# Will this change to a Trainium2 kernel pass its check?

The kernel runs 4 model parts in a row (deberta, vae, musicgen, opt350) on the 8 cores of one Trainium2 chip. It is written with Tile and Bass and kept as a source tree under src/, which a build step joins into one file. The check builds it, runs it in the instruction-level simulator with the race detector on, and compares the outputs with a reference. The source before the change passes.

## The change

~~~diff
--- a/src/common/arena.py
+++ b/src/common/arena.py
@@ -2,7 +2,7 @@
 from concourse import mybir
 import concourse.bass as bass
 from src.common.kit import F32, P
-LIMIT = 206 * 1024
+LIMIT = 207 * 1024
 ALIGN = 64
 @dataclass
 class Buf:
@@ -18,23 +18,29 @@
         for d in self.shape:
             n *= d
         return -(-n // ALIGN) * ALIGN
-def plan(bufs, stages):
-    at = {s: i for i, s in enumerate(stages)}
-    placed = []
-    for b in sorted(bufs, key=lambda b: (-b.bytes() * b.copies, at[b.first])):
+def _first_fit(bufs, at):
+    placed, offsets = [], {}
+    for b in bufs:
         lo, hi, need = at[b.first], at[b.last], b.bytes() * b.copies
         assert lo <= hi, b.name
-        busy = sorted((o.offset, o.offset + o.bytes() * o.copies) for o in placed if at[o.first] <= hi and at[o.last] >= lo)
+        busy = sorted((offsets[o.name], offsets[o.name] + o.bytes() * o.copies) for o in placed if at[o.first] <= hi and at[o.last] >= lo)
         off = 0
         for s, e in busy:
             if off + need <= s:
                 break
             off = max(off, e)
-        b.offset = off
+        offsets[b.name] = off
         placed.append(b)
-    top = max(b.offset + b.bytes() * b.copies for b in placed)
+    return max(offsets[b.name] + b.bytes() * b.copies for b in bufs), offsets
+def plan(bufs, stages):
+    at = {s: i for i, s in enumerate(stages)}
+    size, span = (lambda b: b.bytes() * b.copies), (lambda b: at[b.last] - at[b.first])
+    keys = [lambda b: (-size(b), at[b.first]), lambda b: (-span(b), -size(b)), lambda b: -size(b) * (1 + span(b)), lambda b: (at[b.first], -size(b))]
+    top, offsets = min((_first_fit(sorted(bufs, key=k), at) for k in keys), key=lambda r: r[0])
     assert top <= LIMIT, f"SBUF plan needs {top} bytes of {LIMIT}"
-    return {b.name: b for b in placed}
+    for b in bufs:
+        b.offset = offsets[b.name]
+    return {b.name: b for b in bufs}
 class Arena:
     def __init__(self, tc, sb_pool, ps_pool, table):
         self.tc, self.sb_pool, self.ps_pool, self.table = tc, sb_pool, ps_pool, table
--- a/src/common/exchange.py
+++ b/src/common/exchange.py
@@ -7,6 +7,13 @@
     _broadcast(kit, dst, src, repeat=pattern)
 def scatter(kit, dst, src, pattern):
     _broadcast(kit, dst, src, rearrange=pattern)
+def gather_each(kit, parts):
+    with kit.tc.collective(replica_groups=GROUP, shared_outs=[d for d, _, _ in parts], sems=len(parts)) as cc:
+        incs = [
+            cc.remote_dma_broadcast_einops(dst, src, remote_sem=sem, repeat=pattern) for sem, (dst, src, pattern) in zip(cc.sems, parts)
+        ]
+        for sem, inc, (dst, _, _) in zip(cc.sems, incs, parts):
+            cc.wait_inc(sem, inc, acquire=[dst])
 def _broadcast(kit, dst, src, **how):
     with kit.tc.collective(replica_groups=GROUP, shared_outs=[dst], sems=1) as cc:
         (sem,) = cc.sems
--- a/src/common/norms.py
+++ b/src/common/norms.py
@@ -1,23 +1,29 @@
-from src.common.kit import ACT, ALU, BF16, P
-def columns(kit, v, vb, mean, rstd, out, gain, bias, eps, bank):
+from src.common import order
+from src.common.kit import ACT, ALU, P
+def columns(kit, v, vb, sq, mean, rstd, out, gain, bias, eps, banks):
     nc = kit.nc
     _, tiles, cols = v.shape
     size = tiles * P
-    nc.vector.tensor_copy(vb, v)
-    ps = kit.bank(bank, [P, cols], name="ln")
+    ps = kit.bank(banks[0], [P, cols], name="ln")
     for k in range(tiles):
+        nc.scalar.copy(vb[:, k, :], v[:, k, :])
         nc.tensor.matmul(ps[:], kit.ones[:], vb[:, k, :], start=k == 0, stop=k == tiles - 1)
     nc.vector.tensor_scalar_mul(mean, ps[:], 1.0 / size)
-    nc.vector.tensor_sub(v, v, mean.unsqueeze(1).to_broadcast([P, tiles, cols]))
-    nc.scalar.activation(vb, v, ACT.Square)
-    ps = kit.bank(bank, [P, cols], name="ln")
+    ps = kit.bank(banks[1], [P, cols], name="ln")
     for k in range(tiles):
-        nc.tensor.matmul(ps[:], kit.ones[:], vb[:, k, :], start=k == 0, stop=k == tiles - 1)
-    nc.scalar.activation(rstd, ps[:], ACT.Ln, bias=kit.eps[:, eps : eps + 1], scale=1.0 / size)
-    nc.scalar.activation(rstd, rstd, ACT.Exp, scale=-0.5)
+        nc.vector.tensor_sub(v[:, k, :], v[:, k, :], mean)
+        nc.scalar.activation(sq[:, k, :], v[:, k, :], ACT.Square)
+        nc.tensor.matmul(ps[:], kit.ones[:], sq[:, k, :], start=k == 0, stop=k == tiles - 1)
+    ln_exp(kit, rstd, ps[:], 1.0 / size, eps)
     for k in range(tiles):
         nc.vector.scalar_tensor_tensor(v[:, k, :], v[:, k, :], gain(k), rstd, ALU.mult, ALU.mult)
         nc.scalar.add(out[:, k, :], v[:, k, :], bias(k))
+def ln_exp(kit, out, x, scale, eps):
+    a = kit.nc.scalar
+    load = a.preload_act_table_set("natural_log_exp_and_others")
+    ln = a.activation(out, x, ACT.Ln, bias=kit.eps[:, eps : eps + 1], scale=scale)
+    order.behind(kit, ln, load, "table")
+    a.activation(out, out, ACT.Exp, scale=-0.5)
 def rows(kit, x, out, st, eps, minus_half):
     nc = kit.nc
     width = x.shape[1]
--- a/src/common/stream.py
+++ b/src/common/stream.py
@@ -12,7 +12,7 @@
     return Load(buf, lambda ins: [((slice(0, 1), slice(None)), ins[name][:].rearrange("(a c) -> a c", a=1))])
 class Stream:
     def __init__(self, kit, loads):
-        self.kit, self.todo = kit, list(loads)
+        self.kit, self.todo, self.last = kit, list(loads), None
     def issue(self, upto, gate=None):
         kit = self.kit
         keys = [l.key for l in self.todo]
@@ -22,6 +22,7 @@
             for at, src in load.parts(kit.ins):
                 dma = kit.nc.sync.dma_start(out=t[at], in_=src)
                 order.after(kit, dma, gate, "stream gate")
-                gate = None
+                order.behind(kit, dma, self.last, "stream order")
+                gate, self.last = None, dma
         self.todo = self.todo[n:]
 
--- a/src/deberta/attention.py
+++ b/src/deberta/attention.py
@@ -52,6 +52,9 @@
                 out, kit.state["d_V"][:, b, 64 * h : 64 * h + 64], self.turned[u % 2][:, b, :], start=b == 0, stop=b == KB - 1
             )
         ev.mark("pv", last)
+    def keep_warm(self, n):
+        for _ in range(n):
+            self.kit.nc.tensor.matmul(self.score[0][:, 0:512], self.kit.ones[:], self.kit.filler[:], start=True, stop=True)
     def divide(self, u):
         v, ev, st, prob = self.kit.nc.vector, self.ev, self.st[u % 4], self.prob[u % 3]
         ev.wait(v, "exp", u + 1)
@@ -94,6 +97,8 @@
             for f, u in ((self.divide, k - 2), (self.move_scores, k), (self.move_low, k - 2)):
                 at(u) and f(u)
             at(k - 3) and ends(k - 3) and self.put(k - 3)
+            if k == N + 2:
+                self.keep_warm(26)
             for f, u in ((self.exp, k - 1), (self.move_high, k - 2)):
                 at(u) and f(u)
     def tiles(self):
@@ -106,7 +111,7 @@
         }
 def run(kit):
     kit.state["d_send"] = kit.sb("d_send")
-    kit.nc.gpsimd.memset(kit.state["d_send"][64:128, :, 1, :], 0.0)
+    kit.nc.vector.memset(kit.state["d_send"][64:128, :, 1, :], 0.0)
     p, done = Pipeline(kit), {}
     with kit.tc.tile_critical(name="d_attention", done=done):
         p.run()
--- a/src/deberta/ffn.py
+++ b/src/deberta/ffn.py
@@ -3,10 +3,10 @@
 from src.common.matmul import accumulate
 from src.deberta.config import COLS, EPS, FT, KT
 from src.deberta.plan import VECS
-def layer_norm(kit, v, out, gain, bias, bank):
-    scratch = [kit.sb(n) for n in ("d_vb", "d_mean", "d_rstd")]
+def layer_norm(kit, v, out, gain, bias, banks):
+    scratch = [kit.sb(n) for n in ("d_vb", "d_sq", "d_mean", "d_rstd")]
     norms.columns(
-        kit, v[:], *(s[:] for s in scratch), out[:], lambda k: VECS.column(kit, gain, k), lambda k: VECS.column(kit, bias, k), EPS, bank
+        kit, v[:], *(s[:] for s in scratch), out[:], lambda k: VECS.column(kit, gain, k), lambda k: VECS.column(kit, bias, k), EPS, banks
     )
 def project(kit):
     nc = kit.nc
@@ -19,7 +19,7 @@
         pairs += [(wo[0:64, g, 1, 128 * f : 128 * f + 128], rhs[0:64, g, 1]) for g in range(4)]
         last = accumulate(nc, ps[:], pairs)
         nc.vector.scalar_tensor_tensor(v[:, f, :], ps[:], VECS.column(kit, "o", f), xoT[:, f, :], ALU.add, ALU.add)
-    layer_norm(kit, v, x1, "g_a", "b_a", 4)
+    layer_norm(kit, v, x1, "g_a", "b_a", (4, 5))
     kit.state["d_x1"] = x1
     return last
 def run(kit):
@@ -41,6 +41,6 @@
     v, yT = kit.sb("d_v"), kit.sb("d_yT")
     for f in range(KT):
         nc.vector.scalar_tensor_tensor(v[:, f, :], acc[f // 3][:, f % 3, :], VECS.column(kit, "down", f), x1[:, f, :], ALU.add, ALU.add)
-    layer_norm(kit, v, yT, "g_m", "b_m", 6)
+    layer_norm(kit, v, yT, "g_m", "b_m", (6, 7))
     kit.state["d_yT"] = yT
 
--- a/src/deberta/output.py
+++ b/src/deberta/output.py
@@ -1,4 +1,4 @@
-from src.common import exchange
+from src.common import exchange, order
 from src.common.kit import BF16
 from src.deberta.config import KT
 def rows(kit):
@@ -10,7 +10,8 @@
         ps = kit.bank(6, [128, 3, 128], BF16, "yT")
         for j in range(3):
             for hf in range(2):
-                nc.tensor.transpose(ps[64 * hf : 64 * hf + 64, j, :], cols[:, 3 * half + j, hf, 0:64], kit.ident[:])
+                t = nc.tensor.transpose(ps[64 * hf : 64 * hf + 64, j, :], cols[:, 3 * half + j, hf, 0:64], kit.ident[:])
+                order.behind(kit, t, kit.marks["v_mix"], "output late")
         nc.scalar.copy(y[:, at], ps[:].rearrange("p a b -> p (a b)"))
         ps = kit.bank(7, [128, 2, 3, 128], BF16, "ysT")
         for j in range(3):
--- a/src/deberta/plan.py
+++ b/src/deberta/plan.py
@@ -33,6 +33,7 @@
         Buf("d_down", (FT, D), BF16, "d_load", "d_ffn"),
         Buf("d_v", (KT, COLS), F32, "d_mix", "d_out"),
         Buf("d_vb", (KT, COLS), BF16, "d_mix", "d_out"),
+        Buf("d_sq", (KT, COLS), BF16, "d_mix", "d_out"),
         Buf("d_mean", (COLS,), F32, "d_mix", "d_out"),
         Buf("d_rstd", (COLS,), F32, "d_mix", "d_out"),
         Buf("d_x1", (KT, COLS), BF16, "d_mix", "d_out"),
--- a/src/musicgen/attention.py
+++ b/src/musicgen/attention.py
@@ -83,12 +83,12 @@
     accumulate(kit.nc, ps[:], ((hT[:, k, :], st["m_wv"][:, k, :]) for k in range(KT)))
     kit.nc.scalar.copy(v[:], ps[:])
     mixes = attend(kit, 0, qT, kT, v, st["m_mask"][:])
+    x = project(kit, 0, mixes, st["m_wo"], x, True)
     between[0]()
-    x = project(kit, 0, mixes, st["m_wo"], x, True)
     hT = norm_T(kit, 1, x, 1024, "g_c", "b_c")
     qT = kit.sb("m_qT")
     heads(kit, st["m_wcq"], hT, 2, qT, 0.125)
     mixes = attend(kit, 1, qT, st["m_ckT"], st["m_cv"], None)
+    st["m_x"] = project(kit, 1, mixes, st["m_wco"], x, False)
     between[1]()
-    st["m_x"] = project(kit, 1, mixes, st["m_wco"], x, False)
 
--- a/src/musicgen/load.py
+++ b/src/musicgen/load.py
@@ -1,3 +1,4 @@
+from src.common import order
 from src.common.consts import diagonal
 from src.common.kit import ALU, BF16
 from src.common.matmul import accumulate
@@ -19,7 +20,8 @@
     nc, mem = kit.nc, kit.state["m_mem"]
     ps = kit.bank(6, [128, MT, 128], BF16, "memT")
     for k in range(MT):
-        nc.tensor.transpose(ps[:, k, :], mem[:, 128 * k : 128 * k + 128], kit.ident[:])
+        t = nc.tensor.transpose(ps[:, k, :], mem[:, 128 * k : 128 * k + 128], kit.ident[:])
+        order.behind(kit, t, kit.marks["v_mix"], "memory late")
     memT = kit.sb("m_memT")
     nc.vector.tensor_copy(memT[:], ps[:])
     ckT, cv = kit.sb("m_ckT"), kit.sb("m_cv")
--- a/src/opt350/attention.py
+++ b/src/opt350/attention.py
@@ -55,8 +55,8 @@
 def layer_norm(kit, i, v, out, gain, bias):
     scratch = kit.sb("o_ln", copy=i)
     norms.columns(
-        kit, v[:], kit.sb("o_vb", copy=i)[:], scratch[:, 0, :], scratch[:, 1, :], out[:],
-        lambda k: VECS.column(kit, gain, k), lambda k: VECS.column(kit, bias, k), EPS, 7,
+        kit, v[:], kit.sb("o_vb", copy=i)[:], kit.sb("o_sq", copy=i)[:], scratch[:, 0, :], scratch[:, 1, :], out[:],
+        lambda k: VECS.column(kit, gain, k), lambda k: VECS.column(kit, bias, k), EPS, (6, 7),
     )
 def run(kit):
     nc, st = kit.nc, kit.state
--- a/src/opt350/load.py
+++ b/src/opt350/load.py
@@ -1,3 +1,4 @@
+from src.common import order
 from src.common.consts import diagonal
 from src.common.kit import BF16
 from src.common.stream import Load, row, tiles
@@ -27,6 +28,7 @@
     for i in range(3):
         ps = kit.bank(6 + i % 2, [128, 8, 128], BF16, "kT")
         for j in range(8):
-            nc.tensor.transpose(ps[:, j, :], K[:, 8 * i + j, :], kit.ident[:])
+            t = nc.tensor.transpose(ps[:, j, :], K[:, 8 * i + j, :], kit.ident[:])
+            order.behind(kit, t, kit.marks["m_mix0"], "keys late")
         (nc.scalar.copy if i % 2 else nc.vector.tensor_copy)(KTt[:, 8 * i : 8 * i + 8, 0:128], ps[:])
 
--- a/src/opt350/plan.py
+++ b/src/opt350/plan.py
@@ -28,6 +28,7 @@
         Buf("o_mixes", (8, B), BF16, "o_attn", "o_attn"),
         Buf("o_v", cols, F32, "o_attn", "end", copies=2),
         Buf("o_vb", cols, BF16, "o_attn", "end", copies=2),
+        Buf("o_sq", cols, BF16, "o_attn", "end", copies=2),
         Buf("o_ln", (2, B), F32, "o_attn", "end", copies=2),
         Buf("o_x1", cols, BF16, "o_attn", "end"),
         Buf("o_hf", (FT, B), F32, "o_attn", "end"),
--- a/src/vae/attention.py
+++ b/src/vae/attention.py
@@ -17,21 +17,23 @@
     sq = kit.state["v_bias"][:, 1, :]
     nc.vector.tensor_scalar_mul(sq, VECS.span(kit, "b_q", KT), SCALE)
     spread = lambda v: v.unsqueeze(2).to_broadcast([128, KT, 128])
-    kv, qT = kit.sb("v_kv"), kit.sb("v_qT")
-    out = {}
-    for i, w in enumerate(("v_wk", "v_wq")):
-        ps = kit.bank(2 + i, [128, KT, 128], name="qk")
+    kT, v, qT = kit.sb("v_kv", copy=0), kit.sb("v_kv", copy=1), kit.sb("v_qT")
+    split = lambda t: t[:].rearrange("p (k c) -> p k c", k=KT)
+    def features(w, bank):
+        ps = kit.bank(bank, [128, KT, 128], name="qk")
         for f in range(KT):
             accumulate(nc, ps[:, f, :], ((kit.state[w][:, k, 128 * f : 128 * f + 128], h[:, k, :]) for k in range(KT)))
-        out[w] = ps
+        return ps
+    ps = features("v_wk", 2)
+    nc.vector.tensor_add(split(kT), ps[:], spread(VECS.span(kit, "b_k", KT)))
     ps = kit.bank(4, [128, C], name="v")
     accumulate(nc, ps[:], ((h[:, k, :], kit.state["v_wv"][:, k, :]) for k in range(KT)))
-    nc.vector.tensor_add(kv[:, 0, :].rearrange("p (k c) -> p k c", k=KT), out["v_wk"][:], spread(VECS.span(kit, "b_k", KT)))
-    nc.scalar.copy(kv[:, 1, :], ps[:])
-    kvs = kit.sb("v_kvs")
-    exchange.gather(kit, kvs[:], kv[:], "R p i c -> S p R i c")
-    nc.vector.scalar_tensor_tensor(qT[:], out["v_wq"][:], SCALE, spread(sq), ALU.mult, ALU.add)
-    kit.state.update(v_qT=qT, v_kvs=kvs)
+    nc.scalar.copy(v[:], ps[:])
+    ks, vs = kit.sb("v_kvs", copy=0), kit.sb("v_kvs", copy=1)
+    exchange.gather_each(kit, [(ks[:], kT[:], "R p c -> S p R c"), (vs[:], v[:], "R p c -> S p R c")])
+    ps = features("v_wq", 3)
+    nc.vector.scalar_tensor_tensor(qT[:], ps[:], SCALE, spread(sq), ALU.mult, ALU.add)
+    kit.state.update(v_qT=qT, v_ks=ks, v_vs=vs)
 def turn_x2(kit):
     nc, x2 = kit.nc, kit.state["v_x2"]
     ps = kit.bank(5, [128, C], F32, "x2n")
@@ -40,10 +42,10 @@
     x2n = kit.state["v_x2n"] = kit.sb("v_x2n")
     nc.scalar.copy(x2n[:], ps[:])
 def attend(kit):
-    nc, qT, kvs = kit.nc, kit.state["v_qT"], kit.state["v_kvs"]
+    nc, qT, ks, vs = kit.nc, kit.state["v_qT"], kit.state["v_ks"], kit.state["v_vs"]
     s = kit.bank(0, [128, POS], name="s")
     for r in (0, 4):
-        last = accumulate(nc, s[:, 128 * r : 128 * r + 512], ((qT[:, f, :], kvs[:, r : r + 4, 0, 128 * f : 128 * f + 128]) for f in range(KT)))
+        last = accumulate(nc, s[:, 128 * r : 128 * r + 512], ((qT[:, f, :], ks[:, r : r + 4, 128 * f : 128 * f + 128]) for f in range(KT)))
     kit.mark("v_kvs", last)
     prob, st = kit.sb("v_P"), kit.sb("v_st")
     softmax.rows(kit, s[:], prob[:], st, nc.vector)
@@ -55,7 +57,8 @@
     nc.scalar.copy(PT[:, 4:8, :], ps[:, 4:8, :])
     o = kit.bank(3, [128, KT, 128], name="mix")
     for f in range(KT):
-        accumulate(nc, o[:, f, :], ((kvs[:, r, 1, 128 * f : 128 * f + 128], PT[:, r, :]) for r in range(8)))
+        last = accumulate(nc, o[:, f, :], ((vs[:, r, 128 * f : 128 * f + 128], PT[:, r, :]) for r in range(8)))
+    kit.mark("v_mix", last)
     mixT = kit.sb("v_mixT")
     nc.vector.tensor_add(mixT[:], o[:], VECS.span(kit, "b_v", KT).unsqueeze(2).to_broadcast([128, KT, 128]))
     ps = kit.bank(4, [128, C], name="wo")
--- a/src/vae/plan.py
+++ b/src/vae/plan.py
@@ -29,8 +29,8 @@
         Buf("v_h", (KT, 128), BF16, "v_qkv", "v_qkv"),
         Buf("v_bias", (4, KT), F32, "v_c1", "v_qkv"),
         Buf("v_qT", (KT, 128), BF16, "v_qkv", "v_attn"),
-        Buf("v_kv", (2, C), BF16, "v_qkv", "v_attn"),
-        Buf("v_kvs", (8, 2, C), BF16, "v_qkv", "v_attn"),
+        Buf("v_kv", (C,), BF16, "v_qkv", "v_attn", copies=2),
+        Buf("v_kvs", (8, C), BF16, "v_qkv", "v_attn", copies=2),
         Buf("v_P", (POS,), BF16, "v_attn", "v_attn"),
         Buf("v_PT", (8, 128), BF16, "v_attn", "v_attn"),
         Buf("v_st", (4,), F32, "v_attn", "v_attn"),
~~~

## Review

The diff changes the SBUF planner, Stream ordering, norms and the exchange, adds the mark v_mix and orders transposes behind the marks v_mix and m_mix0. Which files exist in src, so that the main order of the stages can be opened?

~~~text
$ wc -l src/*
    1 src/NAME
  206 src/build.py
   56 src/common/arena.py
   28 src/common/consts.py
   14 src/common/events.py
   34 src/common/exchange.py
   39 src/common/groupnorm.py
   28 src/common/kit.py
    5 src/common/matmul.py
   30 src/common/norms.py
   10 src/common/order.py
    8 src/common/softmax.py
   26 src/common/stream.py
   34 src/common/vectors.py
    9 src/common/warm.py
  115 src/deberta/attention.py
   17 src/deberta/config.py
   45 src/deberta/ffn.py
   10 src/deberta/layer.py
   50 src/deberta/load.py
   34 src/deberta/output.py
   45 src/deberta/plan.py
   47 src/deberta/qkv.py
    6 src/main.py
   93 src/musicgen/attention.py
    7 src/musicgen/config.py
   28 src/musicgen/ffn.py
    8 src/musicgen/layer.py
   32 src/musicgen/load.py
   41 src/musicgen/plan.py
   73 src/opt350/attention.py
   10 src/opt350/config.py
   34 src/opt350/ffn.py
   31 src/opt350/load.py
   39 src/opt350/plan.py
   39 src/schedule.py
   65 src/vae/attention.py
    5 src/vae/config.py
   75 src/vae/conv.py
   15 src/vae/layer.py
   30 src/vae/load.py
   40 src/vae/plan.py
 1562 total
~~~

The listing named the files. What order does src/schedule.py give, and where do the load functions run?

~~~text
$ cat -n src/schedule.py | sed -n '1,39p'
1	from src.common import arena, consts, stream
2	from src.deberta import config as d_config, layer as d_layer, load as d_load, output as d_output, plan as d_plan
3	from src.musicgen import config as m_config, layer as m_layer, load as m_load, plan as m_plan
4	from src.opt350 import attention as o_attention, config as o_config, ffn as o_ffn, load as o_load, plan as o_plan
5	from src.vae import config as v_config, layer as v_layer, load as v_load, plan as v_plan
6	STAGES = [
7	    "d_load", "d_qkv", "d_attn", "d_mix", "d_ffn", "d_out", "v_c1", "v_c2", "v_qkv", "v_attn", "v_out",
8	    "m_self", "m_cross", "m_ffn", "o_qkv", "o_attn", "end",
9	]
10	def shard_spec():
11	    return {**d_config.SHARDS, **v_config.SHARDS, **m_config.SHARDS, **o_config.SHARDS}
12	def run(kit):
13	    bufs = consts.bufs(STAGES[0], STAGES[-1]) + d_plan.bufs() + v_plan.bufs() + m_plan.bufs() + o_plan.bufs()
14	    table = arena.plan(bufs, STAGES)
15	    sb_pool, ps_pool = arena.pools(kit.tc)
16	    with sb_pool as sb, ps_pool as ps:
17	        kit.arena = arena.Arena(kit.tc, sb, ps, table)
18	        consts.build(kit)
19	        loads = d_load.LOADS + v_load.LOADS + m_load.LOADS + o_load.LOADS
20	        kit.stream = stream.Stream(kit, loads)
21	        d_layer.run(kit, lambda: constants(kit))
22	        v_layer.run(kit)
23	        kit.stream.issue("o_V", gate=kit.marks["v_kvs"])
24	        m_layer.hand_over(kit)
25	        m_load.memory(kit)
26	        d_output.rows(kit)
27	        m_layer.run(kit, [lambda: between_self_and_cross(kit), lambda: v_layer.store(kit)])
28	        o_attention.run(kit)
29	        o_ffn.run(kit)
30	def constants(kit):
31	    for vecs in (v_plan.VECS, m_plan.VECS, o_plan.VECS):
32	        vecs.load(kit, kit.nc.gpsimd, 7)
33	    v_load.constants(kit)
34	    m_load.constants(kit)
35	    o_load.constants(kit)
36	def between_self_and_cross(kit):
37	    o_load.turn_keys(kit)
38	    kit.stream.issue("o_down", gate=kit.marks["m_in"])
39	    d_output.run(kit)
~~~

src/schedule.py lines 24 to 27 run m_load.memory and d_output.rows after v_layer.run, and lines 36 to 39 run turn_keys, the stream and d_output.run. How does src/common/arena.py place the tiles, release them and hand out banks?

~~~text
$ cat -n src/common/arena.py | sed -n '1,56p'
1	from dataclasses import dataclass
2	from concourse import mybir
3	import concourse.bass as bass
4	from src.common.kit import F32, P
5	LIMIT = 206 * 1024
6	ALIGN = 64
7	@dataclass
8	class Buf:
9	    name: str
10	    shape: tuple
11	    dtype: object
12	    first: str
13	    last: str
14	    copies: int = 1
15	    offset: int = -1
16	    def bytes(self):
17	        n = mybir.dt.size(self.dtype)
18	        for d in self.shape:
19	            n *= d
20	        return -(-n // ALIGN) * ALIGN
21	def plan(bufs, stages):
22	    at = {s: i for i, s in enumerate(stages)}
23	    placed = []
24	    for b in sorted(bufs, key=lambda b: (-b.bytes() * b.copies, at[b.first])):
25	        lo, hi, need = at[b.first], at[b.last], b.bytes() * b.copies
26	        assert lo <= hi, b.name
27	        busy = sorted((o.offset, o.offset + o.bytes() * o.copies) for o in placed if at[o.first] <= hi and at[o.last] >= lo)
28	        off = 0
29	        for s, e in busy:
30	            if off + need <= s:
31	                break
32	            off = max(off, e)
33	        b.offset = off
34	        placed.append(b)
35	    top = max(b.offset + b.bytes() * b.copies for b in placed)
36	    assert top <= LIMIT, f"SBUF plan needs {top} bytes of {LIMIT}"
37	    return {b.name: b for b in placed}
38	class Arena:
39	    def __init__(self, tc, sb_pool, ps_pool, table):
40	        self.tc, self.sb_pool, self.ps_pool, self.table = tc, sb_pool, ps_pool, table
41	        self.count = 0
42	    def sb(self, name, copy=0, shape=None, dtype=None):
43	        b = self.table[name]
44	        assert copy < b.copies
45	        self.count += 1
46	        return self.sb_pool.tile(
47	            [P, *(shape or b.shape)], dtype or b.dtype, name=f"{name}_{self.count}", offset=b.offset + copy * b.bytes()
48	        )
49	    def bank(self, first, shape, dtype=F32, name="ps"):
50	        self.count += 1
51	        return self.ps_pool.tile(list(shape), dtype, name=f"{name}_{self.count}", offset=first * 2048)
52	def pools(tc):
53	    return (
54	        tc.tile_pool(name="sb", bufs=1),
55	        tc.tile_pool(name="ps", bufs=1, space=bass.MemoryType.PSUM),
56	    )
~~~

src/common/arena.py lines 42 to 51 place tiles at fixed offsets, and the plan now chooses among four placements under 207 KiB. Which Buf lines, shapes, stages and copies exist in src, and which copies lie in a buffer whose stage interval could be too short?

~~~text
$ grep -rnE 'Buf\(' src
src/opt350/plan.py:10:        *(Buf("o_w" + n, (KT, 128), BF16, "v_attn", "o_qkv") for n in ("q", "k", "v")),
src/opt350/plan.py:11:        Buf("o_wo", (KT, D), BF16, "v_attn", "o_attn"),
src/opt350/plan.py:12:        Buf("o_up", (KT, FF), BF16, "v_attn", "end"),
src/opt350/plan.py:13:        Buf("o_down", (FT, D), BF16, "v_attn", "end"),
src/opt350/plan.py:14:        Buf("o_bv", (128,), BF16, "v_attn", "o_qkv"),
src/opt350/plan.py:15:        Buf("o_K", (B, 128), BF16, "v_attn", "m_cross"),
src/opt350/plan.py:16:        Buf("o_V", (B, 128), BF16, "v_attn", "o_attn"),
src/opt350/plan.py:17:        Buf("o_KT", (B, 129), BF16, "m_self", "o_attn"),
src/opt350/plan.py:18:        Buf("o_Q", (B, 64), BF16, "d_load", "o_attn"),
src/opt350/plan.py:19:        Buf("o_vs", (128,), BF16, "d_load", "o_attn"),
src/opt350/plan.py:20:        Buf("o_diag", (B, 2), BF16, "d_load", "o_attn"),
src/opt350/plan.py:21:        Buf("o_new", (B, 2), BF16, "o_attn", "o_attn"),
src/opt350/plan.py:22:        Buf("o_xT", cols, BF16, "o_qkv", "end"),
src/opt350/plan.py:23:        Buf("o_P", (129,), BF16, "o_attn", "o_attn"),
src/opt350/plan.py:24:        Buf("o_PT", (64,), BF16, "o_attn", "o_attn"),
src/opt350/plan.py:25:        Buf("o_st", (4,), F32, "o_attn", "o_attn"),
src/opt350/plan.py:26:        Buf("o_pn", (1,), F32, "o_attn", "o_attn"),
src/opt350/plan.py:27:        Buf("o_mixT", (B,), BF16, "o_attn", "o_attn"),
src/opt350/plan.py:28:        Buf("o_mixes", (8, B), BF16, "o_attn", "o_attn"),
src/opt350/plan.py:29:        Buf("o_v", cols, F32, "o_attn", "end", copies=2),
src/opt350/plan.py:30:        Buf("o_vb", cols, BF16, "o_attn", "end", copies=2),
src/opt350/plan.py:31:        Buf("o_ln", (2, B), F32, "o_attn", "end", copies=2),
src/opt350/plan.py:32:        Buf("o_x1", cols, BF16, "o_attn", "end"),
src/opt350/plan.py:33:        Buf("o_hf", (FT, B), F32, "o_attn", "end"),
src/opt350/plan.py:34:        Buf("o_hid", (FT, B), BF16, "o_attn", "end"),
src/opt350/plan.py:35:        Buf("o_part", cols, F32, "o_attn", "end"),
src/opt350/plan.py:36:        Buf("o_parts", (8, *cols), F32, "o_attn", "end"),
src/opt350/plan.py:37:        Buf("o_y3T", cols, BF16, "end", "end"),
src/opt350/plan.py:38:        Buf("o_y3", (D,), BF16, "end", "end"),
src/deberta/plan.py:14:        Buf("d_xn", (D,), BF16, "d_load", "d_qkv", copies=KB),
src/deberta/plan.py:15:        Buf("d_xT", (KT, S), BF16, "d_load", "d_qkv"),
src/deberta/plan.py:16:        Buf("d_wq", (KT, 256), BF16, "d_load", "d_qkv"),
src/deberta/plan.py:17:        Buf("d_wk", (KT, 256), BF16, "d_load", "d_qkv"),
src/deberta/plan.py:18:        Buf("d_wv", (KT, 192), BF16, "d_load", "d_qkv"),
src/deberta/plan.py:19:        Buf("d_T", (H, T_COLS), BF16, "d_load", "d_attn"),
src/deberta/plan.py:20:        Buf("d_xo", (2, D), BF16, "d_load", "d_attn"),
src/deberta/plan.py:21:        Buf("d_xoT", (KT, COLS), BF16, "d_load", "d_mix"),
src/deberta/plan.py:22:        Buf("d_QT", (2, 640), BF16, "d_qkv", "d_attn"),
src/deberta/plan.py:23:        Buf("d_KT", (2, S), BF16, "d_qkv", "d_attn"),
src/deberta/plan.py:24:        Buf("d_V", (KB, 192), BF16, "d_qkv", "d_attn"),
(130 lines in all)
~~~

The Buf search cut off after 40 of 130 lines, so the vae plan is missing. What stages and sizes does src/vae/plan.py give to v_kv, v_kvs and the tiles near them?

~~~text
$ cat -n src/vae/plan.py | sed -n '1,40p'
1	from src.common.arena import Buf
2	from src.common.kit import BF16, F32
3	from src.common.vectors import Pack, whole
4	from src.vae.config import C, KT, POS
5	VECS = Pack("v_vecs", "d_load", "v_out", [whole(k, "vae_" + k, KT) for k in (
6	    "g_r1", "b_r1", "b_c1c", "time", "g_r2", "b_r2", "b_c2c", "g_at", "b_at", "b_q", "b_k", "b_v")])
7	def bufs():
8	    sq = (KT, C)
9	    return VECS.bufs() + [
10	        Buf("v_c1", (3, *sq), BF16, "d_attn", "v_c1"),
11	        Buf("v_c2", (3, *sq), BF16, "d_attn", "v_c2"),
12	        Buf("v_wq", sq, BF16, "d_attn", "v_qkv"),
13	        Buf("v_wk", sq, BF16, "d_attn", "v_qkv"),
14	        Buf("v_wv", sq, BF16, "d_attn", "v_qkv"),
15	        Buf("v_wo", sq, BF16, "d_attn", "v_out"),
16	        Buf("v_bo", (C,), BF16, "d_attn", "v_out"),
17	        Buf("v_mask", (18,), F32, "d_load", "v_c2"),
18	        Buf("v_group", (128,), F32, "d_load", "v_qkv"),
19	        Buf("v_mhalf", (KT,), F32, "d_load", "v_qkv"),
20	        Buf("v_xT", (KT, 128), BF16, "d_ffn", "v_qkv"),
21	        Buf("v_ex", (KT, 4), F32, "v_c1", "v_qkv", copies=3),
22	        Buf("v_all", (8, KT, 4), F32, "v_c1", "v_qkv", copies=3),
23	        Buf("v_gn", (136,), F32, "v_c1", "v_qkv", copies=3),
24	        Buf("v_stat", (KT, 6), F32, "v_c1", "v_qkv", copies=3),
25	        Buf("v_ends", (2, KT), F32, "v_c1", "v_c2"),
26	        Buf("v_wide", (KT, 130), BF16, "v_c1", "v_c2", copies=2),
27	        Buf("v_x2", (KT, 128), F32, "v_c2", "v_out"),
28	        Buf("v_x2n", (C,), F32, "v_c2", "v_out"),
29	        Buf("v_h", (KT, 128), BF16, "v_qkv", "v_qkv"),
30	        Buf("v_bias", (4, KT), F32, "v_c1", "v_qkv"),
31	        Buf("v_qT", (KT, 128), BF16, "v_qkv", "v_attn"),
32	        Buf("v_kv", (2, C), BF16, "v_qkv", "v_attn"),
33	        Buf("v_kvs", (8, 2, C), BF16, "v_qkv", "v_attn"),
34	        Buf("v_P", (POS,), BF16, "v_attn", "v_attn"),
35	        Buf("v_PT", (8, 128), BF16, "v_attn", "v_attn"),
36	        Buf("v_st", (4,), F32, "v_attn", "v_attn"),
37	        Buf("v_mixT", (KT, 128), BF16, "v_attn", "v_out"),
38	        Buf("v_y1", (C,), BF16, "v_out", "end"),
39	        Buf("v_land", (8, C), BF16, "v_out", "end"),
40	    ]
~~~

vae/plan.py was shown. Which intervals does src/musicgen/plan.py declare for m_x, m_mem, m_memT and the weights that the new placement moves?

~~~text
$ cat -n src/musicgen/plan.py | sed -n '1,41p'
1	from src.common.arena import Buf
2	from src.common.kit import BF16, F32
3	from src.common.vectors import Pack, whole
4	from src.musicgen.config import D, FT, KT, MEM, MT
5	VECS = Pack("m_vecs", "d_load", "m_ffn", [whole(k, "musicgen_" + k, KT) for k in ("g_a", "b_a", "g_c", "b_c", "g_m", "b_m")])
6	def bufs():
7	    return VECS.bufs() + [
8	        *(Buf("m_w" + n, (KT, 128), BF16, "d_ffn", "m_self") for n in ("q", "k", "v")),
9	        Buf("m_wo", (KT, D), BF16, "d_ffn", "m_self"),
10	        Buf("m_wcq", (KT, 128), BF16, "d_ffn", "m_cross"),
11	        Buf("m_wck", (MT, 128), BF16, "d_ffn", "m_cross"),
12	        Buf("m_wcv", (MT, 128), BF16, "d_ffn", "m_cross"),
13	        Buf("m_wco", (KT, D), BF16, "d_ffn", "m_cross"),
14	        Buf("m_up", (KT, 512), BF16, "d_ffn", "m_ffn"),
15	        Buf("m_down", (FT, D), BF16, "d_ffn", "m_ffn"),
16	        Buf("m_mem", (MEM,), BF16, "d_ffn", "m_self"),
17	        Buf("m_memT", (MT, 128), BF16, "v_c1", "m_self"),
18	        Buf("m_shift", (128,), BF16, "d_load", "m_self"),
19	        Buf("m_mask", (128,), F32, "d_load", "m_self"),
20	        Buf("m_odd", (8, 512), BF16, "v_out", "m_self"),
21	        Buf("m_x", (D,), F32, "m_self", "m_ffn", copies=2),
22	        Buf("m_n", (D,), BF16, "m_self", "m_ffn"),
23	        Buf("m_hT", (KT, 128), BF16, "m_self", "m_ffn"),
24	        Buf("m_st", (32,), F32, "m_self", "m_ffn", copies=4),
25	        Buf("m_mhalf", (1,), F32, "d_load", "m_ffn"),
26	        Buf("m_qT", (128,), BF16, "m_self", "m_cross"),
27	        Buf("m_kT", (128,), BF16, "m_self", "m_cross"),
28	        Buf("m_v", (128,), BF16, "m_self", "m_cross"),
29	        Buf("m_ckT", (128,), BF16, "m_self", "m_cross"),
30	        Buf("m_cv", (128,), BF16, "m_self", "m_cross"),
31	        Buf("m_s", (2, 128), F32, "m_self", "m_cross"),
32	        Buf("m_P", (2, 128), BF16, "m_self", "m_cross"),
33	        Buf("m_PT", (2, 128), BF16, "m_self", "m_cross"),
34	        Buf("m_mixT", (128,), BF16, "m_self", "m_cross", copies=2),
35	        Buf("m_mixes", (8, 128), BF16, "m_self", "m_cross", copies=2),
36	        Buf("m_hid", (FT, 128), BF16, "m_ffn", "m_ffn"),
37	        Buf("m_part", (8, 128), F32, "m_ffn", "m_ffn"),
38	        Buf("m_parts", (8, 128), F32, "m_ffn", "m_ffn"),
39	        Buf("m_sum", (128,), BF16, "m_ffn", "m_ffn"),
40	        Buf("m_y2", (8, 128), BF16, "m_ffn", "o_qkv"),
41	    ]
~~~

The musicgen intervals are known. Which intervals do lines 12 to 45 of src/deberta/plan.py declare, in particular for the tiles that d_output uses after the vae stages?

~~~text
$ cat -n src/deberta/plan.py | sed -n '12,45p'
12	def bufs():
13	    return VECS.bufs() + [
14	        Buf("d_xn", (D,), BF16, "d_load", "d_qkv", copies=KB),
15	        Buf("d_xT", (KT, S), BF16, "d_load", "d_qkv"),
16	        Buf("d_wq", (KT, 256), BF16, "d_load", "d_qkv"),
17	        Buf("d_wk", (KT, 256), BF16, "d_load", "d_qkv"),
18	        Buf("d_wv", (KT, 192), BF16, "d_load", "d_qkv"),
19	        Buf("d_T", (H, T_COLS), BF16, "d_load", "d_attn"),
20	        Buf("d_xo", (2, D), BF16, "d_load", "d_attn"),
21	        Buf("d_xoT", (KT, COLS), BF16, "d_load", "d_mix"),
22	        Buf("d_QT", (2, 640), BF16, "d_qkv", "d_attn"),
23	        Buf("d_KT", (2, S), BF16, "d_qkv", "d_attn"),
24	        Buf("d_V", (KB, 192), BF16, "d_qkv", "d_attn"),
25	        Buf("d_P", (S,), BF16, "d_attn", "d_attn", copies=3),
26	        Buf("d_neg", (S,), F32, "d_attn", "d_attn", copies=2),
27	        Buf("d_PT", (KB, 128), BF16, "d_attn", "d_attn", copies=2),
28	        Buf("d_st", (4,), F32, "d_attn", "d_attn", copies=4),
29	        Buf("d_send", (8, 2, 80), BF16, "d_attn", "d_mix"),
30	        Buf("d_recv", (8, 2, 80), BF16, "d_attn", "d_mix"),
31	        Buf("d_wo", (4, 2, D), BF16, "d_load", "d_mix"),
32	        Buf("d_up", (KT, FF), BF16, "d_load", "d_ffn"),
33	        Buf("d_down", (FT, D), BF16, "d_load", "d_ffn"),
34	        Buf("d_v", (KT, COLS), F32, "d_mix", "d_out"),
35	        Buf("d_vb", (KT, COLS), BF16, "d_mix", "d_out"),
36	        Buf("d_mean", (COLS,), F32, "d_mix", "d_out"),
37	        Buf("d_rstd", (COLS,), F32, "d_mix", "d_out"),
38	        Buf("d_x1", (KT, COLS), BF16, "d_mix", "d_out"),
39	        Buf("d_hid", (FT, COLS), BF16, "d_ffn", "d_ffn"),
40	        Buf("d_yT", (KT, COLS), BF16, "d_ffn", "v_out"),
41	        Buf("d_yn", (D,), BF16, "v_c1", "end"),
42	        Buf("d_ys", (2, D), BF16, "v_c1", "end"),
43	        Buf("d_land", (8, D), BF16, "v_c1", "end"),
44	        Buf("d_tiny", (2, D), BF16, "v_c1", "end"),
45	    ]
~~~

src/schedule.py calls d_output.rows in front of m_self and d_output.run between self and cross. Which tiles does src/deberta/output.py read and allocate there, against their declared stages?

~~~text
$ cat -n src/deberta/output.py | sed -n '1,34p'
1	from src.common import exchange
2	from src.common.kit import BF16
3	from src.deberta.config import KT
4	def rows(kit):
5	    nc, yT = kit.nc, kit.state["d_yT"]
6	    cols = yT[:].rearrange("p k (hf c) -> p k hf c", hf=2)
7	    y, small = kit.sb("d_yn"), kit.sb("d_ys")
8	    for half in range(2):
9	        at = slice(384 * half, 384 * half + 384)
10	        ps = kit.bank(6, [128, 3, 128], BF16, "yT")
11	        for j in range(3):
12	            for hf in range(2):
13	                nc.tensor.transpose(ps[64 * hf : 64 * hf + 64, j, :], cols[:, 3 * half + j, hf, 0:64], kit.ident[:])
14	        nc.scalar.copy(y[:, at], ps[:].rearrange("p a b -> p (a b)"))
15	        ps = kit.bank(7, [128, 2, 3, 128], BF16, "ysT")
16	        for j in range(3):
17	            for hf in range(2):
18	                nc.tensor.transpose(ps[0:16, hf, j, :], cols[:, 3 * half + j, hf, 64:80], kit.ident[:])
19	        nc.scalar.copy(small[0:16, :, at], ps[0:16].rearrange("p h a b -> p h (a b)"))
20	    kit.state.update(d_yn=y, d_ys=small)
21	def run(kit):
22	    nc, y, small, out = kit.nc, kit.state["d_yn"], kit.state["d_ys"], kit.outs[0]
23	    land, tiny = kit.sb("d_land"), kit.sb("d_tiny")
24	    def sends(r):
25	        return [(land[:, r, :], y[:]), (tiny[16 * r : 16 * r + 16], small[0:16])]
26	    exchange.to_root(kit, [land[:], tiny[:]], sends, "y0")
27	    def store():
28	        nc.sync.dma_start(out=out[256:384, :], in_=y[:])
29	        nc.sync.dma_start(out=out[384:1280, :].rearrange("(r p) c -> p r c", p=128), in_=land[:, 1:8, :])
30	        lines = out[0:256, :].rearrange("(b hf q) c -> b q hf c", b=2, hf=2)
31	        nc.sync.dma_start(out=lines[0, 0:16], in_=small[0:16])
32	        nc.sync.dma_start(out=lines[0, 16:64], in_=tiny[16:64])
33	        nc.sync.dma_start(out=lines[1], in_=tiny[64:128])
34	    exchange.at_root(kit, store)
~~~

memory allocates m_ckT and m_cv, declared from m_self, before d_output.rows reads d_yT, declared to v_out, so the new offsets decide. Which sizes do the constants, configurations and vector packs give to the planner?

~~~text
$ grep -rnE '^(KT|FT|D|FF|B|C|POS|MT|MEM|S|H|T_COLS|COLS|KB|PAST|[A-Z]+, )[A-Z_, ]*= |Buf\("c_|Buf\(self|Buf\(name|Pack\(|^ +cols = |^ +"[a-z]_|for k in \($|^ +\[?(whole|part|slot|Part)\(' src
src/opt350/config.py:2:B, D, FF, PAST = 24, 1024, 512, 128
src/opt350/config.py:3:KT, FT = D // 128, FF // 128
src/opt350/config.py:5:SHARDS = {f"opt350_w_{n}": (None, ALL) for n in ("q", "k", "v", "up")} | {
src/opt350/plan.py:5:VECS = Pack("o_vecs", "d_load", "end", [whole(k, "opt350_b_" + k, 1) for k in ("q", "k")] + [whole("b_up", "opt350_b_up", FT)] + [
src/opt350/plan.py:6:    whole(k, "opt350_" + k, KT) for k in ("b_o", "g_a", "b_a", "b_down", "g_m", "b_m")])
src/opt350/plan.py:8:    cols = (KT, B)
src/deberta/config.py:1:S, D, FF = 1280, 768, 3072
src/deberta/config.py:2:H, E = 3, 64
src/deberta/config.py:3:KT, KB, FT = D // 128, S // 128, FF // 128
src/deberta/config.py:5:COLS, HALF = 160, 80
src/deberta/config.py:6:T_COLS = S + 1024
src/deberta/config.py:9:SHARDS = {
src/deberta/output.py:6:    cols = yT[:].rearrange("p k (hf c) -> p k hf c", hf=2)
src/deberta/plan.py:5:VECS = Pack("d_vecs", "d_load", "d_out", [
src/deberta/plan.py:9:    whole("o", "deberta_b_o", KT), whole("g_a", "deberta_g_a", KT), whole("b_a", "deberta_b_a", KT),
src/deberta/plan.py:10:    whole("up", "deberta_b_up", FT), whole("down", "deberta_b_down", KT), whole("g_m", "deberta_g_m", KT), whole("b_m", "deberta_b_m", KT),
src/deberta/attention.py:6:CHUNKS = ((0, 512), (512, 512), (1024, 256))
src/deberta/attention.py:9:SPLIT = 3
src/musicgen/config.py:2:T, D, MEM, FF = 128, 1024, 768, 512
src/musicgen/config.py:3:H, E = 2, 64
src/musicgen/config.py:4:KT, MT, FT = D // 128, MEM // 128, FF // 128
src/musicgen/config.py:6:HUGE = 3.0e38
src/musicgen/config.py:7:SHARDS = {f"musicgen_w_{n}": (None, ALL) for n in ("q", "k", "v", "cq", "ck", "cv", "up")} | {"musicgen_w_down": (ALL, None)}
src/musicgen/plan.py:5:VECS = Pack("m_vecs", "d_load", "m_ffn", [whole(k, "musicgen_" + k, KT) for k in ("g_a", "b_a", "g_c", "b_c", "g_m", "b_m")])
src/musicgen/attention.py:71:        cols = slice(512 * half, 512 * half + 512)
src/musicgen/ffn.py:18:        cols = slice(512 * half, 512 * half + 512)
src/vae/config.py:1:C, KT, POS = 512, 4, 1024
src/vae/config.py:3:SCALE = 0.044194174
src/vae/config.py:4:HALF = 64
src/vae/config.py:5:SHARDS = {}
src/vae/plan.py:5:VECS = Pack("v_vecs", "d_load", "v_out", [whole(k, "vae_" + k, KT) for k in (
src/vae/plan.py:6:    "g_r1", "b_r1", "b_c1c", "time", "g_r2", "b_r2", "b_c2c", "g_at", "b_at", "b_q", "b_k", "b_v")])
src/vae/conv.py:5:FIRST, SECOND = (0, 1, 2, 3), (4, 5, 6, 0)
src/vae/conv.py:43:    cols = yT[:].rearrange("p k (hf c) -> p k hf c", hf=2)
src/schedule.py:6:STAGES = [
src/schedule.py:7:    "d_load", "d_qkv", "d_attn", "d_mix", "d_ffn", "d_out", "v_c1", "v_c2", "v_qkv", "v_attn", "v_out",
src/schedule.py:8:    "m_self", "m_cross", "m_ffn", "o_qkv", "o_attn", "end",
src/common/kit.py:8:CORES = 8
src/common/consts.py:6:        Buf("c_ident", (P,), BF16, first, last),
src/common/consts.py:7:        Buf("c_anti", (P,), BF16, first, last),
(49 lines in all)
~~~

The sizes are listed, cut off after 40 of 49 lines. Where does src/musicgen/load.py allocate m_ckT, m_cv and m_memT, and which banks tie these steps to d_output.rows?

~~~text
$ cat -n src/musicgen/load.py | sed -n '1,32p'
1	from src.common.consts import diagonal
2	from src.common.kit import ALU, BF16
3	from src.common.matmul import accumulate
4	from src.common.stream import Load, tiles
5	from src.musicgen.config import HUGE, MT
6	LOADS = [Load("m_mem", lambda ins: [((slice(None),), ins["musicgen_mem"][:, :])])]
7	LOADS += [tiles("m_w" + n, "musicgen_w_" + n) for n in ("q", "k", "v", "ck", "cv", "cq")]
8	LOADS += [tiles("m_wo", "musicgen_w_o", 4), tiles("m_wco", "musicgen_w_co", 4)]
9	LOADS += [tiles("m_up", "musicgen_w_up"), tiles("m_down", "musicgen_w_down")]
10	def constants(kit):
11	    nc = kit.nc
12	    shift, mask, mhalf = kit.sb("m_shift"), kit.sb("m_mask"), kit.sb("m_mhalf")
13	    diagonal(nc, shift[:], 64, -1, 128)
14	    nc.gpsimd.memset(mask[:], HUGE)
15	    nc.gpsimd.affine_select(out=mask[:], in_=mask[:], pattern=[[-1, 128]], base=0, channel_multiplier=1, compare_op=ALU.is_ge, fill=-HUGE)
16	    nc.vector.memset(mhalf[:], -0.5)
17	    kit.state.update(m_shift=shift, m_mask=mask, m_mhalf=mhalf)
18	def memory(kit):
19	    nc, mem = kit.nc, kit.state["m_mem"]
20	    ps = kit.bank(6, [128, MT, 128], BF16, "memT")
21	    for k in range(MT):
22	        nc.tensor.transpose(ps[:, k, :], mem[:, 128 * k : 128 * k + 128], kit.ident[:])
23	    memT = kit.sb("m_memT")
24	    nc.vector.tensor_copy(memT[:], ps[:])
25	    ckT, cv = kit.sb("m_ckT"), kit.sb("m_cv")
26	    ps = kit.bank(6, [128, 128], name="ck")
27	    accumulate(nc, ps[:], ((kit.state["m_wck"][:, k, :], memT[:, k, :]) for k in range(MT)))
28	    nc.scalar.copy(ckT[:], ps[:])
29	    ps = kit.bank(7, [128, 128], name="cv")
30	    accumulate(nc, ps[:], ((memT[:, k, :], kit.state["m_wcv"][:, k, :]) for k in range(MT)))
31	    nc.scalar.copy(cv[:], ps[:])
32	    kit.state.update(m_ckT=ckT, m_cv=cv)
~~~

musicgen/load.py lines 23 to 31 allocate m_ckT and m_cv and chain banks 6 and 7 ahead of d_output.rows, while d_yT is still to be read. Which constant tiles, with which sizes, does src/common/consts.py add to the plan?

~~~text
$ cat -n src/common/consts.py | sed -n '1,28p'
1	from src.common.arena import Buf
2	from src.common.kit import ALU, BF16, F32, P
3	EPS = (1e-05, 1e-06)
4	def bufs(first, last):
5	    return [
6	        Buf("c_ident", (P,), BF16, first, last),
7	        Buf("c_anti", (P,), BF16, first, last),
8	        Buf("c_ones", (P,), BF16, first, last),
9	        Buf("c_ident32", (P,), F32, first, last),
10	        Buf("c_eps", (2,), F32, first, last),
11	        Buf("c_filler", (512,), BF16, first, last),
12	    ]
13	def diagonal(nc, t, base, step, n):
14	    nc.gpsimd.memset(t, 0.0)
15	    nc.gpsimd.affine_select(out=t, in_=t, pattern=[[step, n]], base=base, channel_multiplier=1, compare_op=ALU.not_equal, fill=1.0)
16	def build(kit):
17	    nc = kit.nc
18	    ident, anti, ones, ident32 = (kit.sb(n) for n in ("c_ident", "c_anti", "c_ones", "c_ident32"))
19	    diagonal(nc, ident[:], 0, -1, P)
20	    diagonal(nc, anti[:], -(P - 1), 1, P)
21	    diagonal(nc, ident32[:], 0, -1, P)
22	    nc.vector.memset(ones[:], 1.0)
23	    kit.filler = kit.sb("c_filler")
24	    nc.vector.memset(kit.filler[:], 1.0)
25	    kit.eps = kit.sb("c_eps")
26	    for i, eps in enumerate(EPS):
27	        nc.vector.memset(kit.eps[:, i : i + 1], eps)
28	    kit.ident, kit.anti, kit.ones, kit.ident32 = ident, anti, ones, ident32
~~~

The constants are known. Which tiles and widths does a Pack in src/common/vectors.py add to the plan for each of the four stages, and for which interval?

~~~text
$ cat -n src/common/vectors.py | sed -n '1,34p'
1	from src.common.arena import Buf
2	from src.common.kit import BF16, F32, P
3	def whole(key, source, rows):
4	    return (key, source, 0, rows, P, (0,))
5	class Pack:
6	    def __init__(self, name, first, last, entries):
7	        self.name, self.first, self.last, self.entries = name, first, last, entries
8	        self.at, self.rows = {}, 0
9	        for key, _, _, n, _, _ in entries:
10	            self.at[key] = self.rows
11	            self.rows += n
12	        assert self.rows <= P, self.rows
13	    def bufs(self):
14	        return [Buf(self.name + "_rows", (P,), BF16, self.first, self.last), Buf(self.name, (P,), F32, self.first, self.last)]
15	    def load(self, kit, engine, bank):
16	        nc, n_rows = kit.nc, self.rows
17	        rows = kit.sb(self.name + "_rows")
18	        if any(e[4] < P for e in self.entries):
19	            nc.vector.memset(rows[:n_rows, :], 0.0)
20	        for key, source, skip, n, width, columns in self.entries:
21	            src = kit.ins[source][:].flatten()[skip : skip + n * width].rearrange("(n w) -> n w", w=width)
22	            for c in columns:
23	                engine.dma_start(out=rows[self.at[key] : self.at[key] + n, c : c + width], in_=src)
24	        ps = kit.bank(bank, [P, P], BF16, "vec")
25	        nc.tensor.transpose(ps[:, :n_rows], rows[:n_rows, :], kit.ident[:n_rows, :n_rows])
26	        cols = kit.sb(self.name)
27	        nc.vector.tensor_copy(cols[:, :n_rows], ps[:, :n_rows])
28	        kit.state[self.name] = cols
29	    def column(self, kit, key, i=0):
30	        r = self.at[key] + i
31	        return kit.state[self.name][:, r : r + 1]
32	    def span(self, kit, key, n):
33	        r = self.at[key]
34	        return kit.state[self.name][:, r : r + n]
~~~

vectors.py line 14 adds 768 bytes per pack and consts.py lines 6 to 11 add 2368. With these the third key needs 209600 bytes; it puts d_yT at 179200 to 181120, and m_ckT and m_cv at 179968 to 180480, inside it. d_output.rows still reads d_yT after these allocations. Still open: gather_each's semaphores and preload_act_table_set. Does the build find the cycle?

## Verdict

1. The change adds d_sq and chooses the lowest of four placements under 211968 bytes. Stage d_ffn alone needs 209600. By hand the span key gives over 219000, the size-times-life key 209600; the fourth cannot be lower.
2. That layout has d_yT (d_ffn to v_out) at 179200 to 181120. m_ckT and m_cv take 256 each from m_self to m_cross; m_ckT starts at 179968 and m_cv at 180224.
3. musicgen/load.py line 25 allocates m_ckT and m_cv before output.py lines 13 and 18 read d_yT (schedule.py lines 25 and 26). The declared stages hide this overlap; before, the offsets likely kept them apart.
4. m_ckT waits for d_yT's last transpose. The transposes of d_yT in output.py need banks 6 and 7, which wait for the copies of ck and cv into m_ckT and m_cv (lines 28 and 31). The slots form a cycle. This weighs most.
5. v_mix and stream edges point backwards in trace order, so by themselves they form no cycle.
6. Open: the two semaphores of gather_each and the preloaded table; no deciding lines were read. They are likely sound.

Forecast: deadlock.

## The check

~~~text
tile_stack_deberta_vae_musicgen_opt350.py: 40 modules, 1432 lines
E   concourse.bass_interp.DeadlockException: Deadlock detected!
E   Tile yT_229_2250 (needed by I-2251, InstMatmult from src/deberta/output.py:13) is waiting for a slot of tag 'offset=12288 bytes=2048 bufs=1 align_bytes=32' of pool 'ps' (bufs=1); all of that tag's slots are held by ck_225_2232.
E   Tile ysT_230_2258 (needed by I-2259, InstMatmult from src/deberta/output.py:19) is waiting for a slot of tag 'offset=14336 bytes=2048 bufs=1 align_bytes=32' of pool 'ps' (bufs=1); all of that tag's slots are held by cv_226_2240.
E   Tile m_ckT_223_2230 (needed by I-2239, InstTensorCopy from src/musicgen/load.py:30) is waiting for a slot of tag 'offset=179968 bytes=256 bufs=1 align_bytes=32' of pool 'sb' (bufs=1); live tiles on the bytes of that tag's free slots: d_yT_160_1768.
E   Tile m_cv_224_2231 (needed by I-2247, InstTensorCopy from src/musicgen/load.py:33) is waiting for a slot of tag 'offset=180224 bytes=256 bufs=1 align_bytes=32' of pool 'sb' (bufs=1); live tiles on the bytes of that tag's free slots: d_yT_160_1768.
E   If the tiles on a line above must be live at the same time, raise bufs= for their tag or give some of them another tag.
E   If tiles on the same bytes must be live at the same time, give one of them other bytes, for example with offset= or a larger ring window.
Core 0 deadlocked waiting for tile slot yT_229_2250 (space=PSUM, bytes=262144, tag=Some("offset=12288 bytes=2048 bufs=1 align_bytes=32_ps_98")) in I-2251
Core 0 deadlocked waiting for tile slot ysT_230_2258 (space=PSUM, bytes=262144, tag=Some("offset=14336 bytes=2048 bufs=1 align_bytes=32_ps_98")) in I-2259
Core 0 deadlocked waiting for tile slot m_ckT_223_2230 (space=SB, bytes=32768, tag=Some("offset=179968 bytes=256 bufs=1 align_bytes=32_sb_95")) in I-2239
Core 0 deadlocked waiting for tile slot m_cv_224_2231 (space=SB, bytes=32768, tag=Some("offset=180224 bytes=256 bufs=1 align_bytes=32_sb_95")) in I-2247
(cores stuck: [0]; every core's waits and its program are in check.log)
1 failed
~~~

## Finding the cause

The message shows the cycle: m_ckT and m_cv at 179968 and 180224 wait for d_yT, and output.py's banks 6 and 7 wait for ck and cv. Does src/opt350/load.py also allocate a tile ahead of its declared stage, as o_KT with m_self?

~~~text
$ cat -n src/opt350/load.py | sed -n '1,34p'
1	from src.common import order
2	from src.common.consts import diagonal
3	from src.common.kit import BF16
4	from src.common.stream import Load, row, tiles
5	from src.opt350.config import B
6	def cache_parts(name):
7	    def parts(ins):
8	        return [
9	            ((slice(None), slice(None), slice(64 * h, 64 * h + 64)), ins[name][:, h, :, :].rearrange("b p e -> p b e"))
10	            for h in range(2)
11	        ]
12	    return parts
13	LOADS = [Load("o_K", cache_parts("opt350_k_past")), Load("o_V", cache_parts("opt350_v_past"))]
14	LOADS += [tiles("o_w" + n, "opt350_w_" + n) for n in ("q", "k", "v")] + [row("o_bv", "opt350_b_v"), tiles("o_wo", "opt350_w_o", 4)]
15	LOADS += [tiles("o_up", "opt350_w_up"), tiles("o_down", "opt350_w_down")]
16	def constants(kit):
17	    nc = kit.nc
18	    Q, vs, diag = kit.sb("o_Q"), kit.sb("o_vs"), kit.sb("o_diag")
19	    nc.gpsimd.memset(Q[:], 0.0)
20	    nc.gpsimd.memset(vs[:], 0.0)
21	    for h in range(2):
22	        for j in range(2):
23	            diagonal(nc, diag[32 * h : 32 * h + 32, :, j], 0, -1, B)
24	    kit.state.update(o_Q=Q, o_vs=vs, o_diag=diag)
25	def turn_keys(kit):
26	    nc, K = kit.nc, kit.state["o_K"]
27	    KTt = kit.state["o_KT"] = kit.sb("o_KT")
28	    for i in range(3):
29	        ps = kit.bank(6 + i % 2, [128, 8, 128], BF16, "kT")
30	        for j in range(8):
31	            t = nc.tensor.transpose(ps[:, j, :], K[:, 8 * i + j, :], kit.ident[:])
32	            order.behind(kit, t, kit.marks["m_mix0"], "keys late")
33	        (nc.scalar.copy if i % 2 else nc.vector.tensor_copy)(KTt[:, 8 * i : 8 * i + 8, 0:128], ps[:])
~~~

Among the SBUF tiles, the deadlock names only the pair of m_ckT and m_cv against d_yT. Which lines of src/vae allocate SBUF tiles of other stages, so that an interval shorter than the real use can be found besides these?

~~~text
$ grep -rnE 'kit\.sb\(' src/vae
src/vae/layer.py:10:    land = kit.sb("v_land")
src/vae/conv.py:7:    ex, everyone, scratch = (kit.sb(n, copy=i) for n in ("v_ex", "v_all", "v_gn"))
src/vae/conv.py:42:    yT, xT = kit.state["d_yT"], kit.sb("v_xT")
src/vae/conv.py:45:    stat = kit.sb("v_stat", copy=0)
src/vae/conv.py:49:    wide = kit.sb("v_wide", copy=0)
src/vae/conv.py:55:    shift = kit.sb("v_bias")
src/vae/conv.py:57:    stat, ends = kit.sb("v_stat", copy=1), kit.sb("v_ends")
src/vae/conv.py:62:    wide = kit.sb("v_wide", copy=1)
src/vae/conv.py:71:    x2, stat = kit.sb("v_x2"), kit.sb("v_stat", copy=2)
src/vae/attention.py:10:    h = kit.sb("v_h")
src/vae/attention.py:20:    kT, v, qT = kit.sb("v_kv", copy=0), kit.sb("v_kv", copy=1), kit.sb("v_qT")
src/vae/attention.py:32:    ks, vs = kit.sb("v_kvs", copy=0), kit.sb("v_kvs", copy=1)
src/vae/attention.py:42:    x2n = kit.state["v_x2n"] = kit.sb("v_x2n")
src/vae/attention.py:50:    prob, st = kit.sb("v_P"), kit.sb("v_st")
src/vae/attention.py:52:    PT = kit.sb("v_PT")
src/vae/attention.py:62:    mixT = kit.sb("v_mixT")
src/vae/attention.py:67:    y1 = kit.state["v_y1"] = kit.sb("v_y1")
src/vae/load.py:15:    mask = kit.sb("v_mask")
src/vae/load.py:19:    group = kit.sb("v_group")
src/vae/load.py:24:    mhalf = kit.sb("v_mhalf")
~~~

The declared start of m_ckT and m_cv lies in one plan. Which lines of src/musicgen name these tiles now, and with which stages?

~~~text
$ grep -rnE 'm_ckT|m_cv|m_odd|m_y2' src/musicgen
src/musicgen/layer.py:4:    odd = kit.state["m_odd"] = kit.sb("m_odd")
src/musicgen/plan.py:20:        Buf("m_odd", (8, 512), BF16, "v_out", "m_self"),
src/musicgen/plan.py:29:        Buf("m_ckT", (128,), BF16, "m_self", "m_cross"),
src/musicgen/plan.py:30:        Buf("m_cv", (128,), BF16, "m_self", "m_cross"),
src/musicgen/plan.py:40:        Buf("m_y2", (8, 128), BF16, "m_ffn", "o_qkv"),
src/musicgen/attention.py:7:    nc, odd = kit.nc, kit.state["m_odd"]
src/musicgen/attention.py:91:    mixes = attend(kit, 1, qT, st["m_ckT"], st["m_cv"], None)
src/musicgen/ffn.py:26:    y2 = st["m_y2"] = kit.sb("m_y2")
src/musicgen/load.py:27:    ckT, cv = kit.sb("m_ckT"), kit.sb("m_cv")
src/musicgen/load.py:34:    kit.state.update(m_ckT=ckT, m_cv=cv)
~~~

opt350/load.py lines 25 to 27 allocate o_KT in turn_keys, which runs in the musicgen stages, so o_KT is not ahead of m_self; plan.py lines 29 and 30 are the only lines of src/musicgen declaring m_ckT and m_cv. Does starting both at v_out remove the cycle, and what does the run then show of gather_each?

The message names four slots: m_ckT at 179968 and m_cv at 180224 wait for the bytes of d_yT; yT and ysT in output.py lines 13 and 19 wait for banks 6 and 7, held by ck and cv. musicgen/load.py line 27 allocates m_ckT and m_cv in memory, which schedule.py line 25 runs before d_output.rows reads d_yT. The plan declares the two tiles from m_self and d_yT to v_out, so arena.plan may share their bytes. The copies of ck and cv wait for the last transposes of d_yT, and those wait for the copies. The choice among four sort keys in the changed arena.plan picked a layout that uses this false interval.

~~~diff
--- a/src/musicgen/plan.py
+++ b/src/musicgen/plan.py
@@ -26,8 +26,8 @@
         Buf("m_qT", (128,), BF16, "m_self", "m_cross"),
         Buf("m_kT", (128,), BF16, "m_self", "m_cross"),
         Buf("m_v", (128,), BF16, "m_self", "m_cross"),
-        Buf("m_ckT", (128,), BF16, "m_self", "m_cross"),
-        Buf("m_cv", (128,), BF16, "m_self", "m_cross"),
+        Buf("m_ckT", (128,), BF16, "v_out", "m_cross"),
+        Buf("m_cv", (128,), BF16, "v_out", "m_cross"),
         Buf("m_s", (2, 128), F32, "m_self", "m_cross"),
         Buf("m_P", (2, 128), BF16, "m_self", "m_cross"),
         Buf("m_PT", (2, 128), BF16, "m_self", "m_cross"),
~~~

The plan keeps m_ckT and m_cv off d_yT, since both are live at v_out, and still fits under 211968 bytes. The cycle of slots disappears and the kernel likely builds and passes; the remaining risk is the untested run of gather_each and the preloaded table.

~~~text
tile_stack_deberta_vae_musicgen_opt350.py: 40 modules, 1432 lines
Relative error of output 0 in the simulator: 3.257e-03
Relative error of output 1 in the simulator: 3.986e-03
Relative error of output 2 in the simulator: 4.686e-03
Relative error of output 3 in the simulator: 1.006e-02
1 passed
~~~

## Why

In the changed kernel, arena.plan placed m_ckT at 179968 and m_cv at 180224, on bytes of d_yT, as the deadlock message of the build shows. src/musicgen/plan.py declared both from m_self and src/deberta/plan.py declared d_yT to v_out, yet memory in src/musicgen/load.py allocates both before rows in src/deberta/output.py reads d_yT. The two tiles waited for d_yT, while yT and ysT, the banks of its transposes, waited for banks 6 and 7, held by ck and cv. Declaring both from v_out, with no other edit, passed. The runs do not isolate which part of the change led to this placement: sort keys, limit or buffers. In these runs, the m_self start failed where the chosen offsets overlapped d_yT, and the v_out start held.

Read before the verdict: src/schedule.py:1-39, src/common/arena.py:1-56, src/vae/plan.py:1-40, src/musicgen/plan.py:1-41, src/deberta/plan.py:12-45, src/deberta/output.py:1-34, src/musicgen/load.py:1-32, src/common/consts.py:1-28, src/common/vectors.py:1-34.
